# Will this change to a Trainium2 kernel pass its check?

The kernel runs 3 model parts in a row (lintf, moonenc, read2) on the 8 cores of one Trainium2 chip. It is written with Tile and Bass and kept as a source tree under src/, which a build step joins into one file. The check builds it, runs it in the instruction-level simulator with the race detector on, and compares the outputs with a reference. The source before the change passes.

## The change

~~~diff
--- a/src/moonenc/attend.py
+++ b/src/moonenc/attend.py
@@ -95,6 +95,7 @@
             out_of_psum(K, l, i)
         if i:
             values(K, l, i - 1)
+        spin(1)
     values(K, l, C.TILES - 1)
     divided(K, l)
     K.act.preload_act_table(AF.Gelu_apprx_tanh)
--- a/src/read2/config.py
+++ b/src/read2/config.py
@@ -6,8 +6,8 @@
 _WINDOWS = (
     ((5, "act"), (6, "dve"), (5, "act"), (6, "dve")),
     ((5, "act"), (7, "act"), (6, "act")), ((5, "act"), (7, "dve"), (6, "dve"), (5, "act"), (7, "dve")), ((5, "act"), (7, "act"), (6, "act")),
-    ((5, "act"), (7, "act"), (6, "act"), (5, "dve"), (7, "dve"), (6, "dve")), ((6, "act"), (7, "dve")),
-    ((6, "act"), (7, "dve"), (6, "act"), (7, "dve"), (6, "act"), (7, "dve"), (6, "act")),
+    ((5, "act"), (7, "act"), (6, "act"), (4, "dve"), (5, "act"), (7, "dve"), (6, "act"), (4, "dve"), (5, "dve"), (7, "act")),
+    ((6, "act"), (7, "dve")), ((6, "act"), (7, "dve"), (6, "dve")),
 )
 FILL = sum(_WINDOWS, ())
 _ENDS = [sum(map(len, _WINDOWS[: n + 1])) for n in range(len(_WINDOWS))]
--- a/src/read2/program.py
+++ b/src/read2/program.py
@@ -4,18 +4,23 @@
 def enter(K):
     def spin(count):
         warm.spin(K.pe, K.c.ident, banks.bank(K.pairs, 3), count)
+    K.pool.wait_ge(K.lm.out_b, 16 * 2)
+    K.pool.sem_inc(K.mm.vec, 1)
+    for e in (K.act, K.dve):
+        e.wait_ge(K.mm.vec, 7)
     K.dve.wait_ge(K.mm.dvC, 18)
     mlp.enter(K)
     fill.window(K, WINDOWS[4])
-    spin(8)
+    spin(1)
     mlp.hidden(K)
+    spin(4)
     mlp.partial(K)
     fill.window(K, WINDOWS[5])
     mlp.residual(K)
     spin(2)
     mlp.total(K)
     fill.window(K, WINDOWS[6])
-    spin(4)
+    spin(2)
 def leave(K):
     readout.run(K)
     combine.mixer(K)
--- a/src/schedule.py
+++ b/src/schedule.py
@@ -73,7 +73,6 @@
         K.sp.sem_inc(K.gone2, 1)
         for n in ("qkv0", "qkv1", "mix0", "mix1"):
             K.pool.wait_ge(getattr(K.mm, "out_" + n), 16)
-        K.pool.wait_ge(K.lm.out_b, 16 * 2)
         K.pool.wait_ge(K.rm.sent, 16 * 8)
         K.pool.sem_inc(K.end2, 1)
     nc.sync.dma_start(outs[2][:, :], K.r.finA[:])
~~~

## Review

The change moves a wait on lm.out_b and changes fill windows. What does src/schedule.py hold around the removed wait?

~~~text
$ cat -n src/schedule.py | sed -n '1,80p'
1	from types import SimpleNamespace
2	from src import order
3	from src.common import banks, exchange, stream
4	from src.common.consts import Consts
5	from src.common.names import AF, BF
6	from src.lintf import loads as lintf_loads
7	from src.lintf import program as lintf
8	from src.lintf.plan import Marks as LintfMarks
9	from src.lintf.plan import Plan as LintfPlan
10	from src.moonenc import loads as moonenc_loads
11	from src.moonenc import program as moonenc
12	from src.moonenc.plan import Marks as MoonencMarks
13	from src.moonenc.plan import Plan as MoonencPlan
14	from src.read2 import fill
15	from src.read2 import loads as read2_loads
16	from src.read2 import program as read2
17	from src.read2.config import FILL
18	from src.read2.plan import Marks as Read2Marks
19	from src.read2.plan import Plan as Read2Plan
20	def setup(tc, ins):
21	    nc = tc.nc
22	    K = SimpleNamespace(tc=tc, nc=nc, pe=nc.tensor, act=nc.scalar, dve=nc.vector, pool=nc.gpsimd, sp=nc.sync)
23	    K.pairs, K.ring, K.c = banks.place(nc), stream.ring(tc), Consts(nc)
24	    K.made, K.vec, K.end, K.end2, K.gone, K.gone2 = (tc.alloc_semaphore(n) for n in ("made", "vec", "end", "end2", "gone", "gone2"))
25	    K.l, K.lm = LintfPlan(nc), LintfMarks(tc)
26	    K.m, K.mm = MoonencPlan(nc, K.l.y), MoonencMarks(tc)
27	    K.r, K.rm = Read2Plan(nc, K.m.y), Read2Marks(tc)
28	    K.ins = {n: {k[len(n) + 1 :]: v for k, v in ins.items() if k.startswith(n + "_")} for n in ("lintf", "moonenc", "read2")}
29	    return K
30	def weights(K):
31	    loads = lintf_loads.loads(K.l, K.c, K.ins["lintf"]) | moonenc_loads.loads(K.m, K.c, K.ins["moonenc"]) | read2_loads.loads(K.r, K.ins["read2"])
32	    stream.run(K.act, K, order.EARLY, order.N, loads)
33	    stream.run(K.sp, K, order.FIRST, order.N, loads)
34	    pid = K.sp.partition_id()
35	    loads |= lintf_loads.own(K.l, K.ins["lintf"], pid) | moonenc_loads.own(K.c, K.ins["moonenc"], pid)
36	    stream.run(K.sp, K, order.OWN + order.REST, order.N, loads)
37	def spread_results(K, y0, y1):
38	    K.pool.wait_ge(K.rm.land_h2, 16)
39	    exchange.gather(K.pool, y0[:, :, :], K.l.y[:], K.rm.land_y0, K.rm.sent, "R p f -> S R p f")
40	    exchange.gather(K.pool, y1[:, :, :], K.m.y[:], K.rm.land_y1, K.rm.sent, "R p f -> S R p f")
41	    K.sp.wait_ge(K.rm.land_y0, 16)
42	    K.sp.wait_ge(K.rm.land_y1, 16)
43	    K.sp.sem_inc(K.gone, 1)
44	def placed(K):
45	    own = [getattr(K.r, n) for n in K.r.READOUT]
46	    found = []
47	    for plan in (K.c, K.l, K.m, K.r):
48	        for v in vars(plan).values():
49	            found += v if isinstance(v, list) else list(v.values()) if isinstance(v, dict) else [v]
50	    found = [t for t in found if hasattr(t, "alloc_name") and all(t is not o for o in own)]
51	    both = [K.c.ident, K.r.h2A, K.r.tab, K.r.tabT, K.r.tab4, *K.pairs]
52	    return [t[:] for t in found + K.pairs], [t[:] for t in own + both if t is not K.r.finA]
53	def run(tc, ins, outs):
54	    K = setup(tc, ins)
55	    nc = tc.nc
56	    y = [nc.dram_tensor(f"y{n}_all", [8, 96, width], BF) for n, width in ((0, 1024), (1, 416))]
57	    layers, readout_only = placed(K)
58	    with tc.tile_critical(name="layers", done={(K.end, 1): layers, (K.gone, 1): [t[:, :, :] for t in y]}):
59	        K.act.preload_act_table(AF.Exp)
60	        weights(K)
61	        lintf.run(K)
62	        moonenc.run(K)
63	        read2.enter(K)
64	        spread_results(K, *y)
65	        fill.wait_all(K, K.pool, len(FILL))
66	        K.pool.sem_inc(K.end, 1)
67	    for n in range(2):
68	        nc.sync.dma_start(outs[n].rearrange("(i s r) c -> s i r c", s=8, r=16), y[n][:, :, :].rearrange("s (i r) c -> s i r c", r=16))
69	    tc.no_sync_barrier()
70	    with tc.tile_critical(name="readout", done={(K.end2, 1): readout_only, (K.gone2, 1): [K.r.finA[:]]}):
71	        read2.leave(K)
72	        K.sp.wait_ge(K.rm.land_fin, 16)
73	        K.sp.sem_inc(K.gone2, 1)
74	        for n in ("qkv0", "qkv1", "mix0", "mix1"):
75	            K.pool.wait_ge(getattr(K.mm, "out_" + n), 16)
76	        K.pool.wait_ge(K.lm.out_b, 16 * 2)
77	        K.pool.wait_ge(K.rm.sent, 16 * 8)
78	        K.pool.sem_inc(K.end2, 1)
79	    nc.sync.dma_start(outs[2][:, :], K.r.finA[:])
~~~

How does src/read2/config.py build FILL, _ENDS and WINDOWS?

~~~text
$ cat -n src/read2/config.py | sed -n '1,60p'
1	D, WIDE, EXTRA, HID, OWN, EPS = 576, 416, 160, 192, 16, 1e-6
2	KB, KP = 6, 96
3	GROUPS, TILES = 6, 8
4	HALF = 288
5	SLOT = (1, 2, 3, 0, 4, 5)
6	_WINDOWS = (
7	    ((5, "act"), (6, "dve"), (5, "act"), (6, "dve")),
8	    ((5, "act"), (7, "act"), (6, "act")), ((5, "act"), (7, "dve"), (6, "dve"), (5, "act"), (7, "dve")), ((5, "act"), (7, "act"), (6, "act")),
9	    ((5, "act"), (7, "act"), (6, "act"), (5, "dve"), (7, "dve"), (6, "dve")), ((6, "act"), (7, "dve")),
10	    ((6, "act"), (7, "dve"), (6, "act"), (7, "dve"), (6, "act"), (7, "dve"), (6, "act")),
11	)
12	FILL = sum(_WINDOWS, ())
13	_ENDS = [sum(map(len, _WINDOWS[: n + 1])) for n in range(len(_WINDOWS))]
14	WINDOWS = [range(end - len(w), end) for w, end in zip(_WINDOWS, _ENDS)]
~~~

The table sums to the same count: windows 4 to 6 held 6+2+7=15 and hold 10+2+3=15 after the change, with bank 4 newly used. How does src/moonenc/program.py order banks, windows and T.vec?

~~~text
$ cat -n src/moonenc/program.py | sed -n '1,70p'
1	from src.common import banks, warm
2	from src.lintf import config as LC
3	from src.lintf import late
4	from src.moonenc import attend, mlp, normed, project
5	from src.moonenc import config as C
6	from src.read2 import fill
7	from src.read2.config import WINDOWS
8	def prepare(K):
9	    K.pool.memset(K.m.hM[96:, 3, :], 1.0).then_inc(K.mm.vec, 1)
10	    for n, t in enumerate((K.m.qT, K.m.kT)):
11	        K.pool.wait_ge(K.mm.vec, 3 + n)
12	        K.pool.memset(t[:], 0.0).then_inc(K.mm.vec, 1)
13	def run(K):
14	    M, T = K.m, K.mm
15	    def spin(bank, count):
16	        warm.spin(K.pe, K.c.ident, banks.bank(K.pairs, bank), count)
17	    for n, sends in (("ready", 1), ("mix", 1), ("h", 4), ("p", 4)):
18	        K.pool.wait_ge(getattr(K.lm, "out_" + n), 16 * sends)
19	    K.pool.sem_inc(T.vec, 1)
20	    for e in (K.pe, K.act, K.dve):
21	        e.wait_ge(T.vec, 6)
22	    fill.wait_all(K, K.pe, WINDOWS[0].stop)
23	    for l in range(2):
24	        K.dve.wait_ge(K.lm.y if l == 0 else T.dvC, 1 if l == 0 else C.DV_C)
25	        normed.rows(K, M.x0 if l == 0 else M.x[:], T.dvA, T.poA, l * C.PO_A, l * C.DV_A)
26	        if l == 0:
27	            late.window(K, LC.LATE_WINDOWS[0])
28	            spin(4, 2)
29	        else:
30	            fill.window(K, WINDOWS[1])
31	            spin(4, 4)
32	        normed.turned(K, M.hT, C.GAIN + 2 * l, 0, T.peA, T.acA, T.dvA, l * C.PE_A, l * C.AC_A, l * C.DV_A)
33	        spin(4, 2)
34	        project.sums(K, l)
35	        project.turn_by_position(K, l)
36	        if l == 0:
37	            late.window(K, LC.LATE_WINDOWS[1])
38	            spin(0, 6)
39	            late.send(K, 0)
40	            late.wait_all(K, K.pe, LC.LATE_WINDOWS[1].stop)
41	        else:
42	            fill.window(K, WINDOWS[2])
43	            spin(0, 6)
44	            fill.wait_all(K, K.pe, WINDOWS[2].stop)
45	        attend.run(K, l)
46	        if l == 0:
47	            late.window(K, LC.LATE_WINDOWS[2])
48	            spin(0, 3)
49	            mlp.merge(K, l, lambda: (late.window(K, LC.LATE_WINDOWS[3]), spin(0, 6)))
50	            late.send(K, 1)
51	            late.wait_all(K, K.pe, 12)
52	        else:
53	            late.total(K, 1)
54	            spin(0, 3)
55	            mlp.merge(K, l, lambda: (fill.window(K, WINDOWS[3]), spin(0, 5), K.pe.wait_ge(K.lm.y, 3)))
56	            fill.wait_all(K, K.pe, WINDOWS[3].stop)
57	        mlp.hidden(K, l)
58	        mlp.second(K, l)
~~~

What does src/read2/fill.py wait for per step, and how does it track a bank between steps?

~~~text
$ cat -n src/read2/fill.py | sed -n '1,80p'
1	from src.common import banks, gaps, mm
2	from src.common.names import AF, P
3	from src.common.stream import RING
4	from src.read2 import config as C
5	from src.order import N
6	def wait_all(K, engine, units):
7	    gaps.wait_all(engine, K.rm.fd, K.rm.fa, C.FILL, units)
8	def turns(K, units):
9	    pe, R = K.pe, K.r
10	    for u in units:
11	        g, b = (u // 4, u % 4) if u < 24 else (u - 24, 4)
12	        gaps.wait_bank(pe, K.rm.fd, K.rm.fa, C.FILL, u)
13	        load = N[f"r.tab{g}"]
14	        pe.wait_ge(K.ring[load % RING], 16 * (load // RING + 1))
15	        out = banks.half(K.pairs, C.FILL[u][0])
16	        if b < 4:
17	            pairs = [(out[:, t * P : (t + 1) * P], R.tab[:, g * C.TILES + t, b * P : (b + 1) * P]) for t in range(C.TILES)]
18	        else:
19	            pairs = [(out[64 * (t // 4) : 64 * (t // 4) + 64, (t % 4) * P : (t % 4 + 1) * P], R.tab[:, g * C.TILES + t, 512:]) for t in range(C.TILES)]
20	        mm.turn(pe, K.c.ident, pairs).then_inc(K.rm.fp, 1)
21	def out(K, units, engine):
22	    R = K.r
23	    for u in units:
24	        if C.FILL[u][1] != engine:
25	            continue
26	        g, b = (u // 4, u % 4) if u < 24 else (u - 24, 4)
27	        src = banks.half(K.pairs, C.FILL[u][0])
28	        dst, src = (R.tabT[:, C.SLOT[g], b, :], src) if b < 4 else (R.tab4[:, g, :], src[:, :512])
29	        if engine == "dve":
30	            K.dve.wait_ge(K.rm.fp, u + 1)
31	            K.dve.tensor_copy(dst, src).then_inc(K.rm.fd, 1)
32	        else:
33	            K.act.wait_ge(K.rm.fp, u + 1)
34	            K.act.activation(dst, src, AF.Copy).then_inc(K.rm.fa, 1)
35	def window(K, units):
36	    turns(K, units)
37	    out(K, units, "act")
38	    out(K, units, "dve")
~~~

What are the banks and waits of src/read2/mlp.py, whose stages lie between the windows?

~~~text
$ cat -n src/read2/mlp.py | sed -n '1,80p'
1	from src.common import banks, exchange, mm, norm
2	from src.common.names import AF, OP
3	from src.common.stream import RING
4	from src.read2 import config as C
5	from src.order import N
6	def wait_load(K, engine, name):
7	    n = N["r." + name]
8	    engine.wait_ge(K.ring[n % RING], 16 * (n // RING + 1))
9	def inverse_rms(K, first, second, dv0, po0, meanwhile=None):
10	    dve, pool, R, T = K.dve, K.pool, K.r, K.rm
11	    mean, var = R.mv[:, 0:1], R.mv[:, 1:2]
12	    norm.moments(dve, R.st[:, 0:1], first, first.shape[-1])
13	    norm.moments(dve, R.st[:, 1:2], second, second.shape[-1]).then_inc(T.dv, 1)
14	    dve.wait_ge(T.dv, dv0 + 1)
15	    dve.bn_aggr(R.mv[:], R.st[:]).then_inc(T.dv, 1)
16	    dve.wait_ge(T.dv, dv0 + 2)
17	    dve.scalar_tensor_tensor(R.ms[:], mean, mean, var, OP.mult, OP.add).then_inc(T.dv, 1)
18	    dve.wait_ge(T.dv, dv0 + 3)
19	    dve.tensor_scalar(R.ms[:], R.ms[:], C.EPS, None, OP.add).then_inc(T.dv, 1)
20	    pool.wait_ge(T.dv, dv0 + 4)
21	    norm.inverse(pool, R.rstd[:], R.ms[:], K.c.half[: C.OWN]).then_inc(T.po, 1)
22	    if meanwhile:
23	        meanwhile()
24	    dve.wait_ge(T.po, po0 + 1)
25	def enter(K):
26	    dve, pool, R, T = K.dve, K.pool, K.r, K.rm
27	    inverse_rms(K, R.y, R.y[:, : C.EXTRA], 0, 0)
28	    wait_load(K, dve, "g_m")
29	    dve.scalar_tensor_tensor(R.h1[:, : C.WIDE], R.y, R.rstd[:], R.gain[:, 0, : C.WIDE], OP.mult, OP.mult)
30	    dve.scalar_tensor_tensor(R.h1[:, C.WIDE :], R.y[:, : C.EXTRA], R.rstd[:], R.gain[:, 0, C.WIDE :], OP.mult, OP.mult).then_inc(T.dv, 1)
31	    pool.wait_ge(T.dv, 5)
32	    exchange.gather(pool, R.h1A[:], R.h1[:], T.land_h1, T.sent, "R r c -> S (R r) c")
33	def hidden(K):
34	    pe, act, dve, R, T = K.pe, K.act, K.dve, K.r, K.rm
35	    x = R.h1A[:].rearrange("p (c b) -> p b c", b=C.KB)
36	    pe.wait_ge(T.land_h1, 16)
37	    turned = [banks.half(K.pairs, n)[: C.KP, :384] for n in range(2)]
38	    for n in range(2):
39	        mm.turn(pe, K.c.ident, [(turned[n][:, b * 128 : (b + 1) * 128], x[:, 3 * n + b, :]) for b in range(3)]).then_inc(T.pe, 1)
40	    dve.wait_ge(T.pe, 1)
41	    dve.tensor_copy(R.hT[:, 0:3, :].rearrange("p b t -> p (b t)"), turned[0]).then_inc(T.dv, 1)
42	    act.wait_ge(T.pe, 2)
43	    act.activation(R.hT[:, 3:6, :].rearrange("p b t -> p (b t)"), turned[1], AF.Copy).then_inc(T.ac, 1)
44	    for n in ("gate", "up"):
45	        wait_load(K, pe, n)
46	    pe.wait_ge(T.dv, 6)
47	    pe.wait_ge(T.ac, 1)
48	    acc = banks.bank(K.pairs, 2)
49	    mm.chain(pe, acc[:, : 2 * C.HID], [(R.hT[:, b, :], R.gu[:, b, :]) for b in range(C.KB)]).then_inc(T.pe, 1)
50	    act.wait_ge(T.pe, 3)
51	    act.activation(R.th[:], acc[:, : C.HID], AF.Tanh, scale=0.5).then_inc(T.ac, 1)
52	    dve.wait_ge(T.ac, 2)
53	    dve.scalar_tensor_tensor(R.th[:], R.th[:], 1.0, acc[:, : C.HID], OP.add, OP.mult).then_inc(T.dv, 1)
54	    dve.wait_ge(T.dv, 7)
55	    dve.scalar_tensor_tensor(R.hid[:], R.th[:], 0.5, acc[:, C.HID : 2 * C.HID], OP.mult, OP.mult).then_inc(T.dv, 1)
56	def partial(K):
57	    pe, act, dve, pool, R, T = K.pe, K.act, K.dve, K.pool, K.r, K.rm
58	    out = banks.half(K.pairs, 3)[: C.KP, :256]
59	    hid = R.hid[:].rearrange("p (c m) -> p m c", m=2)
60	    pe.wait_ge(T.dv, 8)
61	    mm.turn(pe, K.c.ident, [(out[:, m * 128 : (m + 1) * 128], hid[:, m, :]) for m in range(2)]).then_inc(T.pe, 1)
62	    dve.wait_ge(T.pe, 4)
63	    dve.tensor_copy(R.hidT[:].rearrange("p m t -> p (m t)"), out).then_inc(T.dv, 1)
64	    wait_load(K, pe, "wd")
65	    pe.wait_ge(T.dv, 9)
66	    for n in range(2):
67	        at = slice(n * C.HALF, (n + 1) * C.HALF)
68	        acc = banks.bank(K.pairs, 4 + n)[:, : C.HALF]
69	        mm.chain(pe, acc, [(R.hidT[:, m, :], R.wd[:, m, at]) for m in range(2)]).then_inc(T.pe, 1)
70	        if n == 0:
71	            dve.wait_ge(T.pe, 5)
72	            dve.tensor_copy(R.part[:, at], acc).then_inc(T.dv, 1)
73	        else:
74	            act.wait_ge(T.pe, 6)
75	            act.activation(R.part[:, at], acc, AF.Copy).then_inc(T.ac, 1)
76	    pool.wait_ge(T.dv, 10)
77	    pool.wait_ge(T.ac, 3)
78	    exchange.scatter(pool, R.ptA[:], R.part[:], T.land_pt, T.sent, "R (S r) c -> S (R r) c", r=C.OWN)
79	def residual(K):
80	    R, z = K.r, K.pairs[0][: C.OWN, :, : C.HALF]
~~~

fill.turns calls gaps.wait_bank for each unit. Which earlier unit on the same bank does src/common/gaps.py wait for?

~~~text
$ cat -n src/common/gaps.py | sed -n '1,40p'
1	def moved(table, u):
2	    engine = table[u][1]
3	    return engine, sum(e == engine for _, e in table[: u + 1])
4	def wait_out(engine, dve_mark, act_mark, table, u):
5	    by, count = moved(table, u)
6	    engine.wait_ge(dve_mark if by == "dve" else act_mark, count)
7	def wait_all(engine, dve_mark, act_mark, table, units):
8	    for by, mark in (("dve", dve_mark), ("act", act_mark)):
9	        engine.wait_ge(mark, sum(e == by for _, e in table[:units]))
10	def wait_bank(engine, dve_mark, act_mark, table, u):
11	    before = [w for w in range(u) if table[w][0] == table[u][0]]
12	    if before:
13	        wait_out(engine, dve_mark, act_mark, table, before[-1])
~~~

The MLP of moonenc precedes the read2 enter stage. Which banks does src/moonenc/mlp.py use last, and who drains them before window 4?

~~~text
$ cat -n src/moonenc/mlp.py | sed -n '1,70p'
1	from src.common import banks, mm, warm
2	from src.common.names import AF, OP, P
3	from src.common.stream import RING
4	from src.moonenc import config as C
5	from src.moonenc import normed
6	from src.order import N
7	def wait_load(K, name):
8	    n = N["m." + name]
9	    K.pe.wait_ge(K.ring[n % RING], 16 * (n // RING + 1))
10	def merge(K, l, meanwhile):
11	    pe, dve, M, T = K.pe, K.dve, K.m, K.mm
12	    pe0, dv0 = l * C.PE_C, l * C.DV_C
13	    pe.wait_ge(T.land_mix[l], 16)
14	    x = M.mixA[:].rearrange("p s e -> p (s e)").rearrange("p (c b) -> p b c", b=4)
15	    out = banks.half(K.pairs, 0)
16	    mm.turn(pe, K.c.ident, [(out[: C.KP, b * C.OWN : (b + 1) * C.OWN], x[:, b, :]) for b in range(4)]).then_inc(T.peC, 1)
17	    dve.wait_ge(T.peC, pe0 + 1)
18	    dve.tensor_copy(M.mT[:].rearrange("p b t -> p (b t)"), out[: C.KP, : 4 * C.OWN]).then_inc(T.dvC, 1)
19	    wait_load(K, f"wo{l}")
20	    warm.spin(pe, K.c.ident, banks.bank(K.pairs, 6), 2)
21	    pe.wait_ge(T.dvC, dv0 + 1)
22	    acc = banks.bank(K.pairs, 1)[: C.OWN, : C.D]
23	    mm.chain(pe, acc, [(M.mT[:, b, :], M.w["o"][:, b, :]) for b in range(C.KB)]).then_inc(T.peC, 1)
24	    dve.wait_ge(T.peC, pe0 + 2)
25	    dve.tensor_tensor(M.x[:], acc, M.x0 if l == 0 else M.x[:], OP.add).then_inc(T.dvC, 1)
26	    dve.wait_ge(T.dvC, dv0 + 2)
27	    meanwhile()
28	    normed.rows(K, M.x[:], T.dvC, T.poC, l * C.PO_C, dv0 + 2)
29	    normed.turned(K, M.hM, C.GAIN + 2 * l + 1, 1, T.peC, T.acC, T.dvC, pe0 + 2, l * C.AC_C, dv0 + 2)
30	def hidden(K, l):
31	    pe, act, M, T = K.pe, K.act, K.m, K.mm
32	    wait_load(K, f"up{l}")
33	    wait_load(K, f"b_up{l}")
34	    warm.spin(pe, K.c.ident, banks.bank(K.pairs, 6), 2)
35	    pe.wait_ge(T.dvC, l * C.DV_C + 8)
36	    pe.wait_ge(T.acC, l * C.AC_C + 2)
37	    m = 0
38	    for g, count in enumerate(C.UP):
39	        acc = banks.bank(K.pairs, 4 + g)
40	        for n in range(count):
41	            pairs = []
42	            for b in range(C.KB):
43	                k = C.KP + (b == C.KB - 1)
44	                pairs.append((M.up[:k, b, :].rearrange("p (c m) -> p m c", m=C.HB)[:, m + n, :], M.hM[:k, b, :]))
45	            last = mm.chain(pe, acc[:, n * C.OWN : (n + 1) * C.OWN], pairs)
46	        last.then_inc(T.peC, 1)
47	        act.wait_ge(T.peC, l * C.PE_C + 5 + g)
48	        dst = M.hid[:, m : m + count, :].rearrange("p m t -> p (m t)")
49	        act.activation(dst, acc[:, : count * C.OWN], AF.Gelu_apprx_tanh).then_inc(T.acC, 1)
50	        m += count
51	    act.preload_act_table(AF.Exp)
52	def second(K, l):
53	    pe, dve, M, T = K.pe, K.dve, K.m, K.mm
54	    acc = banks.bank(K.pairs, 0)[: C.OWN, : C.D]
55	    row = slice(C.ROW, C.ROW + 1)
56	    wait_load(K, "b_dn")
57	    mm.chain(pe, acc, [(K.c.ones[row, : C.OWN], K.c.rows[row, l * C.D : (l + 1) * C.D])], stop=False)
58	    wait_load(K, f"dn{l}")
59	    m = 0
60	    for g, count in enumerate(C.UP):
61	        pe.wait_ge(T.acC, l * C.AC_C + 3 + g)
62	        last = mm.chain(pe, acc, [(M.hid[:, m + n, :], M.dn[:, m + n, :]) for n in range(count)], start=False, stop=g == 2)
63	        m += count
64	    last.then_inc(T.peC, 1)
65	    dve.wait_ge(T.peC, l * C.PE_C + 8)
66	    dve.tensor_tensor(M.x[:] if l == 0 else M.y[:], acc, M.x[:], OP.add).then_inc(T.dvC, 1)
~~~

Read2's buffers may lie over lintf's or moonenc's. What are the placements in src/read2/plan.py, of tabT, tab4 and tab above all?

~~~text
$ cat -n src/read2/plan.py | sed -n '1,70p'
1	from src.common.arena import ZONES, Zone
2	from src.common.names import BF, F32, P
3	from src.read2.config import D, GROUPS, HID, KB, KP, OWN, TILES
4	class Plan:
5	    READOUT = ("stA", "pkA", "finA", "h2T", "pr", "pT", "o", "pack", "raw", "nm", "al", "gs", "stat", "cf", "cs", "small", "wide", "mixer", "fin")
6	    def __init__(self, nc, y):
7	        z = Zone(nc, "read", "r")
8	        self.gu = z.put("gu", [KP, KB, 2 * HID], BF)
9	        self.wd = z.put("wd", [KP, 2, D], BF)
10	        self.gain = z.put("gain", [OWN, 2, D], BF)
11	        self.h1A = z.put("h1A", [P, D], BF)
12	        self.ptA = z.put("ptA", [P, D], BF)
13	        self.h2A = z.put("h2A", [P, D], BF)
14	        self.stA = z.put("stA", [OWN, 8, 2], F32)
15	        self.tab = Zone(nc, "table", "r").put("tab", [P, GROUPS * TILES, D], BF)
16	        span = sum(ZONES[n][1] for n in ("mlp", "qkv", "x", "norm"))
17	        self.tabT = Zone(nc, "mlp", "r", span=span).put("tabT", [P, GROUPS, 4, 1024], BF)
18	        z = Zone(nc, "wo", "r")
19	        self.tab4 = z.put("tab4", [P, GROUPS, 512], BF)
20	        self.pkA = z.put("pkA", [P, D], BF)
21	        self.finA = z.put("finA", [P, D], BF)
22	        self.y = y[:OWN]
23	        z = Zone(nc, "turnw", "r")
24	        self.h1 = z.put("h1", [OWN, D], BF)
25	        self.hT = z.put("hT", [KP, KB, P], BF)
26	        self.th = z.put("th", [P, HID], F32)
27	        self.hid = z.put("hid", [P, HID], BF)
28	        self.hidT = z.put("hidT", [KP, 2, P], BF)
29	        self.part = z.put("part", [P, D], BF)
30	        self.h2 = z.put("h2", [OWN, D], BF)
31	        self.h2T = z.put("h2T", [P, 5, P], BF)
32	        self.pr = z.put("pr", [P, 2, 1024], BF)
33	        self.pT = z.put("pT", [P, 2, TILES, P], BF)
34	        self.o = z.put("o", [P, 2, D // 2], F32)
35	        self.pack = z.put("pack", [P, D], BF)
36	        self.st = z.put("st", [OWN, 2, 6], F32)
37	        self.mv = z.put("mv", [OWN, 2], F32)
38	        self.ms = z.put("ms", [OWN, 1], F32)
39	        self.rstd = z.put("rstd", [OWN, 1], F32)
40	        self.raw = z.put("raw", [P, 8], F32)
41	        self.nm = z.put("nm", [P, 8], F32)
42	        self.al = z.put("al", [P, 8], F32)
43	        self.gs = z.put("gs", [P, 8], F32)
44	        self.stat = z.put("stat", [P, 2], F32)
45	        self.cf = z.put("cf", [OWN, 8], F32)
46	        self.cs = z.put("cs", [OWN, 8], F32)
47	        self.small = z.put("small", [OWN, 8], F32)
48	        self.wide = z.put("wide", [OWN, 8, OWN], BF)
49	        self.mixer = z.put("mixer", [P, OWN], BF)
50	        self.fin = z.put("fin", [OWN, D], BF)
51	NAMES = ("pe", "ac", "dv", "po", "fp", "fd", "fa", "sc", "mx", "ex", "tn", "ev", "va", "acc", "peC", "acC", "dvC", "sent")
52	LANDS = ("h1", "pt", "h2", "st", "pk", "fin", "y0", "y1")
53	class Marks:
54	    def __init__(self, tc):
55	        for n in NAMES:
56	            setattr(self, n, tc.alloc_semaphore("r_" + n))
57	        for n in LANDS:
58	            setattr(self, "land_" + n, tc.alloc_semaphore("r_land_" + n, fresh=True))
~~~

Unit u maps to group u//4 below 24 and to group u - 24 from there on; window 4 now spans units 15 to 24 against 15 to 20 before. What are the zone offsets in src/common/arena.py behind tabT, tab4 and turnw?

~~~text
$ cat -n src/common/arena.py | sed -n '1,30p'
1	ZONES = {}
2	BASE = 16512
3	def _lay(sizes):
4	    at = BASE
5	    for name, size in sizes:
6	        ZONES[name] = (at, size)
7	        at += size
8	_lay([("const", 6656), ("turnw", 37440), ("table", 55296), ("read", 13120),
9	      ("wo", 16384), ("mlp", 16384), ("qkv", 8192), ("x", 12288), ("norm", 12288), ("hid", 6144), ("keep", 28256)])
10	END = max(a + n for a, n in ZONES.values())
11	class Zone:
12	    def __init__(self, nc, zone, layer, span=None):
13	        self.nc, self.layer, (self.start, self.size) = nc, layer, ZONES[zone]
14	        self.size = span or self.size
15	        self.at = 0
16	    def put(self, name, shape, dtype, at=None):
17	        at = self.at if at is None else at
18	        n = 1
19	        for d in shape[1:]:
20	            n *= d
21	        n *= 4 if "32" in str(dtype) else 2
22	        assert at % 32 == 0 and at + n <= self.size, (name, at, n, self.size)
23	        self.at = at + (n + 31) // 32 * 32
24	        return self.nc.alloc_sbuf_tensor_at(f"{self.layer}_{name}", list(shape), dtype, offset=self.start + at)
~~~

Window 4 now spans units 15 to 24, with units 20 to 23 writing tabT slot 5 and unit 24 writing tab4 slot 0. Which lintf tensors, part and got among them, does src/lintf/plan.py place in those zones?

~~~text
$ cat -n src/lintf/plan.py | sed -n '1,50p'
1	from src.common.arena import Zone
2	from src.common.names import BF, F32, P
3	class Plan:
4	    def __init__(self, nc):
5	        def zone(name):
6	            return Zone(nc, name, "l")
7	        self.x = zone("x").put("x", [P, 6, 1024], BF)
8	        self.xh = zone("hid").put("xh", [P, 3, 1024], BF)
9	        self.hT = zone("norm").put("hT", [P, 8, 768], BF)
10	        z = zone("qkv")
11	        self.wq, self.wk, self.wv = (z.put(n, [P, 8, P], BF) for n in ("wq", "wk", "wv"))
12	        self.wo = zone("wo").put("wo", [P, 8, 1024], BF)
13	        z = zone("mlp")
14	        self.wd = z.put("wd", [P, 4, 1024], BF)
15	        self.wu = z.put("wu", [P, 8, 512], BF)
16	        self.h2A = zone("x").put("h2A", [P, 6144], BF)
17	        self.got = zone("norm").put("got", [P, 6, 1024], BF)
18	        self.hid = zone("hid").put("hid", [P, 4, 768], BF)
19	        self.part = zone("wo").put("part", [P, 6, 1024], BF)
20	        z = zone("keep")
21	        self.qT = z.put("qT", [P, 768], BF)
22	        self.kT = z.put("kT", [P, 768], BF)
23	        self.e = z.put("e", [P, 2, 384], F32)
24	        self.xh2 = z.put("xh2", [96, 1024], BF, at=3072)
25	        z.at = 6144
26	        self.ktok = z.put("ktok", [P, 5, P], BF)
27	        self.va = z.put("va", [P, 6, 2, 65], BF)
28	        self.A = z.put("A", [P, 2, 6, P], BF)
29	        self.state = z.put("state", [P, 5, 130], BF)
30	        self.mix = z.put("mix", [P, 6, P], BF)
31	        self.mixT = z.put("mixT", [P, 8, 6, 16], BF)
32	        self.mixA = z.put("mixA", [P, 8, 96], BF)
33	        self.xo = z.put("xo", [96, 1024], BF)
34	        self.h2 = z.put("h2", [P, 6, 8, 16], BF)
35	        z.at = 21696
36	        self.x2 = z.put("x2", [96, 1024], F32)
37	        self.y = z.put("y", [96, 1024], BF)
38	        self.st = z.put("st", [P, 2, 2, 6], F32)
39	        self.mv = z.put("mv", [P, 6, 2], F32)
40	        self.rstd = z.put("rstd", [P, 6], F32)
41	        self.nmr = z.put("nmr", [P, 3], F32)
42	        self.den = z.put("den", [P, 6, 2], F32)
43	NAMES = ("pe1", "ac1", "dv1", "po1", "pe2", "ac2", "dv2", "pe3", "ac3", "dv3", "po3", "up", "hid", "dn", "pd", "pa", "sm", "bp", "bd", "ba", "bs", "y", "ready", "out_ready", "out_mix", "out_h", "out_p", "out_b")
44	LANDS = ("mix", "h0", "h1", "h2", "h3", "p0", "p1", "p2", "p3", "b0", "b1")
45	class Marks:
46	    def __init__(self, tc):
47	        for n in NAMES:
48	            setattr(self, n, tc.alloc_semaphore("l_" + n, fresh=n == "ready"))
49	        for n in LANDS:
50	            setattr(self, "land_" + n, tc.alloc_semaphore("l_land_" + n, fresh=True))
~~~

The new wait asks for 32 of out_b before the vec increment. In src/lintf/late.py, how many sends feed out_b, what do they read, and what does total read?

~~~text
$ cat -n src/lintf/late.py | sed -n '1,39p'
1	from src.common import banks, exchange, gaps, mm
2	from src.common.names import AF, OP, P
3	from src.lintf import config as C
4	def columns(n):
5	    return slice(C.NEXT + C.LATE_N * n, C.NEXT + C.LATE_N * (n + 1))
6	def window(K, units):
7	    pe, act, dve, L, M = K.pe, K.act, K.dve, K.l, K.lm
8	    for u in units:
9	        i, at = u // 2, columns(u % 2)
10	        gaps.wait_bank(pe, M.bd, M.ba, C.LATE, u)
11	        acc = banks.bank(K.pairs, C.LATE[u][0])[:, : C.LATE_N]
12	        mm.chain(pe, acc, [(L.hid[:, m, i * P : (i + 1) * P], L.wd[:, m, at]) for m in range(4)]).then_inc(M.bp, 1)
13	        if C.LATE[u][1] == "dve":
14	            dve.wait_ge(M.bp, u + 1)
15	            dve.tensor_copy(L.part[:, i, at], acc).then_inc(M.bd, 1)
16	        else:
17	            act.wait_ge(M.bp, u + 1)
18	            act.activation(L.part[:, i, at], acc, AF.Copy).then_inc(M.ba, 1)
19	def send(K, half):
20	    pool, L, M = K.pool, K.l, K.lm
21	    pool.wait_ge(K.mm.land_qkv0, 16)
22	    gaps.wait_all(pool, M.bd, M.ba, C.LATE, 6 * half + 6)
23	    tiles, at = slice(3 * half, 3 * half + 3), slice(C.NEXT, C.D)
24	    mark = M.land_b1 if half else M.land_b0
25	    exchange.scatter(pool, L.got[:, tiles, at], L.part[:, tiles, at], mark, M.out_b, "R (S r) i c -> S (R r) i c", r=16)
26	def total(K, pair):
27	    pe, dve, L, M, c = K.pe, K.dve, K.l, K.lm, K.c
28	    pe.wait_ge(M.land_b0, 16)
29	    pe.wait_ge(M.land_b1, 16)
30	    row = slice(C.ROW_D, C.ROW_D + 1)
31	    for n in range(2):
32	        at = columns(n)
33	        pairs = [(c.ones[row, :96], c.rows[row, at])] + [(c.pick[:, 80 - 16 * i : 176 - 16 * i], L.got[:, i, at]) for i in range(6)]
34	        acc = banks.bank(K.pairs, 2 * pair + n)[:96, : C.LATE_N]
35	        mm.chain(pe, acc, pairs).then_inc(M.bs, 1)
36	        dve.wait_ge(M.bs, n + 1)
37	        dve.tensor_tensor(L.y[:, at], acc, L.x2[:, at], OP.add).then_inc(M.y, 1)
38	def wait_all(K, engine, units):
39	    gaps.wait_all(engine, K.lm.bd, K.lm.ba, C.LATE, units)
~~~

Copies by ACT and DVE wait for vec at 7 in the change. Where is the moonenc vec semaphore, spelled M.vec, T.vec or mm.vec, incremented and waited for?

~~~text
$ grep -rnE '(M|T|mm|marks)\.vec|K\.vec|prepare\(|turn_by|M, T|M = K|late\.send|\bvec\b.*inc' src
src/schedule.py:24:    K.made, K.vec, K.end, K.end2, K.gone, K.gone2 = (tc.alloc_semaphore(n) for n in ("made", "vec", "end", "end2", "gone", "gone2"))
src/moonenc/mlp.py:11:    pe, dve, M, T = K.pe, K.dve, K.m, K.mm
src/moonenc/mlp.py:31:    pe, act, M, T = K.pe, K.act, K.m, K.mm
src/moonenc/mlp.py:53:    pe, dve, M, T = K.pe, K.dve, K.m, K.mm
src/moonenc/project.py:7:    pool, c, M = K.pool, K.c, K.mm
src/moonenc/project.py:10:    pool.tensor_scalar(c.turn[:, 0], c.turn_raw[:], C.SCALE, None, OP.mult).then_inc(M.vec, 1)
src/moonenc/project.py:11:    pool.tensor_copy(c.turn[:, 1], c.turn_raw[:]).then_inc(M.vec, 1)
src/moonenc/project.py:13:    pe, M, T = K.pe, K.m, K.mm
src/moonenc/project.py:20:def turn_by_position(K, l):
src/moonenc/project.py:21:    act, dve, pool, M, T = K.act, K.dve, K.pool, K.m, K.mm
src/moonenc/project.py:33:    dve.wait_ge(T.vec, 2)
src/moonenc/normed.py:5:    dve, pool, M = K.dve, K.pool, K.m
src/moonenc/attend.py:5:    pe, act, dve, M, T = K.pe, K.act, K.dve, K.m, K.mm
src/moonenc/attend.py:21:    pe, M, T = K.pe, K.m, K.mm
src/moonenc/attend.py:35:    act, M, T = K.act, K.m, K.mm
src/moonenc/attend.py:62:    pe, M, T = K.pe, K.m, K.mm
src/moonenc/attend.py:69:    dve, pool, M, T = K.dve, K.pool, K.m, K.mm
src/moonenc/program.py:8:def prepare(K):
src/moonenc/program.py:9:    K.pool.memset(K.m.hM[96:, 3, :], 1.0).then_inc(K.mm.vec, 1)
src/moonenc/program.py:11:        K.pool.wait_ge(K.mm.vec, 3 + n)
src/moonenc/program.py:12:        K.pool.memset(t[:], 0.0).then_inc(K.mm.vec, 1)
src/moonenc/program.py:14:    M, T = K.m, K.mm
src/moonenc/program.py:19:    K.pool.sem_inc(T.vec, 1)
src/moonenc/program.py:21:        e.wait_ge(T.vec, 6)
src/moonenc/program.py:35:        project.turn_by_position(K, l)
src/moonenc/program.py:39:            late.send(K, 0)
src/moonenc/program.py:50:            late.send(K, 1)
src/lintf/norm1.py:11:    vectors.turn(pe, c, psum, C.VEC, 4, C.D, 8).then_inc(K.vec, 1)
src/lintf/norm1.py:12:    act.wait_ge(K.vec, 1)
src/lintf/norm1.py:13:    vectors.out(act, c.cols[:, :32], psum, 4, 8).then_inc(K.vec, 1)
src/lintf/norm1.py:19:    dve, pool, act, L, M = K.dve, K.pool, K.act, K.l, K.lm
src/lintf/norm1.py:40:    pe, L, M = K.pe, K.l, K.lm
src/lintf/norm1.py:58:    act, M = K.act, K.lm
src/lintf/norm1.py:59:    act.wait_ge(K.vec, 2)
src/lintf/norm1.py:65:    dve, M = K.dve, K.lm
src/lintf/norm1.py:66:    dve.wait_ge(K.vec, 2)
src/lintf/mix.py:5:    pe, L, M = K.pe, K.l, K.lm
src/lintf/mix.py:21:    dve, L, M = K.dve, K.l, K.lm
src/lintf/mix.py:28:    pe, act, L, M = K.pe, K.act, K.l, K.lm
src/lintf/mix.py:45:    pe, L, M = K.pe, K.l, K.lm
(59 lines in all)
~~~

The grep showed two increments of vec in src/moonenc/project.py, three in prepare and one sem_inc, six in all, so seven follows only the new increment. The waits of 16 per send in src/moonenc/program.py line 18 make 32 for two sends likely.

## Verdict

1. The change moves units 21 to 24 into window 4, uses bank 4, moves the out_b wait ahead of the copies of windows 4 to 6, and changes spins. Units remain 30.
2. SBUF: unit 24 (ACT) writes tab4[0] at wo bytes 0 to 1023, inside L.part, which late.send reads. The final out_b wait did not precede these copies. Now Pool waits for 32 after both sends, then raises mm.vec; ACT and DVE wait for 7. Increments of vec are 2 in project, 3 in prepare, 1 in run, so 7 needs the new one.
3. Units 20 to 23 write slot 5, over L.got. late.total reads it on PE behind land_b0 and land_b1; each copy waits on fp, later on PE.
4. PSUM: moonenc hidden's ACT reads of banks 4 to 6 end before second's acC waits on PE. wait_bank orders reuse between fill units on one bank. partial's banks 4 and 5 follow dv 6 and ac 1, which stand behind window 4 on DVE and ACT.
5. Bank 3 spins follow lm.y 3, dvC and acC waits.
6. Deadlock: unit 20 already needed r.tab5; Pool's wait depends on sends already issued, so no cycle is seen.
7. Pool waits for all 30. Heaviest risk is step 2, and it closes. The amount per send is only inferred.

Forecast: passes.

## The check

~~~text
tile_stack_lintf_moonenc_read2.py: 41 modules, 1659 lines
Relative error of output 0 in the simulator: 3.094e-03
Relative error of output 1 in the simulator: 3.559e-03
Relative error of output 2 in the simulator: 8.994e-03
1 passed
~~~

## What the pass rests on

The check passed, so the moved copies keep an order. The late sends read L.part columns 416 to 1023, which for tile 0 are bytes 832 to 2047, and unit 24 writes tab4[0] at bytes 0 to 1023 of the same zone. Does the order between them rest on the out_b wait in src/read2/program.py?

The Pool wait for 32 of out_b holds back mm.vec 7, and so ACT and DVE, until both late sends have read L.part. Unit 24, now in window 4, lets ACT write tab4[0] over bytes 832 to 1023 of L.part tile 0. Its PE turn follows land_b0 and land_b1, which mark arrivals from the peers and not all local reads. Without the wait, the race detector should report the send's read against ACT's write as a data race.

~~~diff
--- a/src/read2/program.py
+++ b/src/read2/program.py
@@ -4,7 +4,6 @@
 def enter(K):
     def spin(count):
         warm.spin(K.pe, K.c.ident, banks.bank(K.pairs, 3), count)
-    K.pool.wait_ge(K.lm.out_b, 16 * 2)
     K.pool.sem_inc(K.mm.vec, 1)
     for e in (K.act, K.dve):
         e.wait_ge(K.mm.vec, 7)
~~~

Data race: the detector should raise RaceCondition between the late send's read of l_part and the ACT activation of unit 24 writing r_tab4, at src/read2/fill.py line 34, likely on the first core to arrive there.

~~~text
tile_stack_lintf_moonenc_read2.py: 41 modules, 1658 lines
E   concourse.bass_interp.WorkerRaceCondition: Worker process crashed during simulation: 1 (exit code 1), 2 (exit code 1), 3 (exit code 1), 4 (exit code 1), 5 (exit code 1), 6 (exit code 1), 7 (exit code 1), 8 (exit code 1)
E   Worker 1 raised bass_rust.RaceCondition: Single-core race (core 0)
E   WRITE(timed_kernel/r_tab4_174) without proper synchronization with prior op READ(timed_kernel/l_part_117) that updates l_out_b to 16, but this WRITE only waited on l_out_b >= 0. The prior op reads the source of core 0's remote-DMA group 11: 8 of 8 directions arrived; core 0 semaphore 160: arrival value 2, this WRITE is ordered after 16; core 5 semaphore 160: arrival value 4, this WRITE is ordered after 0; core 6 semaphore 160: arrival value 4, this WRITE is ordered after 0; core 7 semaphore 160: arrival value 4, this WRITE is ordered after 0; core 1 semaphore 160: arrival value 4, this WRITE is ordered after 0; core 3 semaphore 160: arrival value 4, this WRITE is ordered after 0; core 2 semaphore 160: arrival value 6, this WRITE is ordered after 0; core 4 semaphore 160: arrival value 6, this WRITE is ordered after 0 (semaphore values counted in increments since the start of the program).
E   Prior Instruction I-1338 :  PL RemoteDMABroadcastHostgenTriggerAnt wait:S[l_ba]>=5 out=[dt.bfloat16@timed_kernel/l_got_115_set+416:[[6144, 128], [1024, 3], [1, 608]]] in=[dt.bfloat16@timed_kernel/l_part_117_set+416:[[6144, 128], [1024, 3], [1, 608]]] contiguous_bytes=1216 remote_sem=160 remote_sem_name=l_land_b0 local_sem_update=SyncUpdate(sync_type='semaphore', id=150, ant_name='l_out_b', update_mode='sem-add-imm', update_value=16, update_reg=None) src_stride_d=4194304 src_stride_i=262144 src_stride_j=2048 dst_stride_s=4194304 dst_stride_i=262144 dst_stride_j=2048 dim_i=16 dim_j=3 dst_shared=False cce=0 cce_dtype=0 replica_group_size=8 port_peer_only=False  layer=timed_kernel
E   Current Instruction I-2401 : ACT Activation wait:S[r_fp]>=25 out=[dt.bfloat16@timed_kernel/r_tab4_174_set:[[3072, 128], [1, 512]]] in=[dt.bfloat16@pair3_set+1024:[[2048, 128], [1, 512]], 0, 1, 0] func=ActivationFunctionType.Copy  update:S[r_fa]++1 layer=timed_kernel
E   Prior READ AP: PhysicalAccessPattern(ap=[[6144, 16], [1024, 3], [1, 608]], offset=416, dtype=dt.bfloat16, dynamic_ap_info=None, memref='timed_kernel/l_part_117', memsetref='timed_kernel/l_part_117_set', shape_register=None, bass_ap=None)
E   Current WRITE AP: PhysicalAccessPattern(ap=[[3072, 128], [1, 512]], offset=0, dtype=dt.bfloat16, dynamic_ap_info=None, memref='timed_kernel/r_tab4_174', memsetref='timed_kernel/r_tab4_174_set', shape_register=None, bass_ap=None)
E   Shadow view of prior READ:963
E   Shadow view of current WRITE:506
E   Prior Instruction Traceback:
E     File "test_sim_stack_lintf_moonenc_read2.py", line 1161, in test_tile_stack_lintf_moonenc_read2
E       _rtest()
E     File "test_sim_stack_lintf_moonenc_read2.py", line 867, in test_tile_stack_lintf_moonenc_read2
E       _ret = tile_stack_lintf_moonenc_read2_kernel(tc, ins, outs)
E     File "src/main.py:12, in tile_stack_lintf_moonenc_read2_kernel
E       schedule__run(tc, ins, outs)
E     File "src/schedule.py:62, in schedule__run
E       moonenc_program__run(K)
E     File "src/moonenc/program.py:39, in moonenc_program__run
E       lintf_late__send(K, 0)
E     File "src/lintf/late.py:25, in lintf_late__send
E       common_exchange__scatter(pool, L.got[:, tiles, at], L.part[:, tiles, at], mark, M.out_b, "R (S r) i c -> S (R r) i c", r=16)
E     File "src/common/exchange.py:2, in common_exchange__scatter
E       return pool.remote_dma_broadcast_einops(dst, src, remote_sem=recv, local_sem=local, rearrange=pattern, sizes=sizes or None)
E     File "concourse/bass.py", line 830, in remote_dma_broadcast_einops
E   Current Instruction Traceback:
E     File "test_sim_stack_lintf_moonenc_read2.py", line 1161, in test_tile_stack_lintf_moonenc_read2
E       _rtest()
E     File "test_sim_stack_lintf_moonenc_read2.py", line 867, in test_tile_stack_lintf_moonenc_read2
E       _ret = tile_stack_lintf_moonenc_read2_kernel(tc, ins, outs)
E     File "src/main.py:12, in tile_stack_lintf_moonenc_read2_kernel
E       schedule__run(tc, ins, outs)
E     File "src/schedule.py:63, in schedule__run
E       read2_program__enter(K)
E     File "src/read2/program.py:12, in read2_program__enter
E       read2_fill__window(K, read2_config__WINDOWS[4])
E     File "src/read2/fill.py:37, in read2_fill__window
E       read2_fill__out(K, units, "act")
E     File "src/read2/fill.py:34, in read2_fill__out
E       K.act.activation(dst, src, common_names__AF.Copy).then_inc(K.rm.fa, 1)
E   caused by RuntimeError: in instruction I-2401: OpDebugInfo(OpDebugInfoData { op_name: None, tensorizer_id: None, filename: Some("tile_stack_lintf_moonenc_read2.py"), lineno: Some(1112), bass_funcname: Some("read2_fill__out"), kernel_name: Some("test_tile_stack_lintf_moonenc_read2:timed_kernel"), 
E   (The other workers' errors are in this exception's `raised`, and on stderr.)
1 failed
~~~

## Why

In src/read2/program.py, Pool waits for 32 of l_out_b before raising mm.vec to 7, for which ACT and DVE wait. In the changed window 4, ACT's copy of unit 24 writes r_tab4 over bytes of l_part that late.send in src/lintf/late.py reads. The changed kernel passed; with just the out_b wait removed, the run ended in a RaceCondition between the first late send's read and that write. The runs do not isolate the other changes, such as bank 4 or the spins, nor the order of DVE's copies.

Unit 24's copy over l_part held in window 6 (on DVE), emitted after mlp.total with out_b awaited at the end of the readout block, and held in window 4 (on ACT) behind the out_b wait; it failed in window 4 without that wait.

Read before the verdict: src/schedule.py:1-80, src/read2/config.py:1-60, src/moonenc/program.py:1-70, src/read2/fill.py:1-80, src/read2/mlp.py:1-80, src/common/gaps.py:1-40, src/moonenc/mlp.py:1-70, src/read2/plan.py:1-70, src/common/arena.py:1-30, src/lintf/plan.py:1-50, src/lintf/late.py:1-39.
